# Will this change to a Trainium2 kernel pass its check?

The kernel runs 3 model parts in a row (glmedge, zamba, falcon3) on the 8 cores of one Trainium2 chip. It is written with Tile and Bass and kept as a source tree under src/, which a build step joins into one file. The check builds it, runs it in the instruction-level simulator with the race detector on, and compares the outputs with a reference. The source before the change passes.

## The change

~~~diff
--- a/src/schedule.py
+++ b/src/schedule.py
@@ -33,7 +33,7 @@
     turn_x(1, False, True)
     loom.weave(qkv.project(k, g, 1), *attend)
     loom.until(lambda: attend[0].done, *attend)
-    k.stream.release(4, behind=k.exchange.last)
+    k.stream.release(12)
     attend.append(Side(attention.attend(k, g, 1, lambda: prologue.squares(k, g, 2))))
     loom.weave(qkv.project(k, g, 2), *attend)
     attend.append(Side(attention.attend(k, g, 2)))
@@ -42,7 +42,7 @@
     loom.weave(wo.attention_out(k, g, 0), attend[1])
     wo.second_norm(k, g, 0)
     z.load_weights()
-    k.stream.release(behind=k.exchange.last)
+    k.stream.release()
     loom.until(lambda: attend[1].done and attend[2].done, *attend)
     loom.weave(wo.attention_out(k, g, 1))
     wo.second_norm(k, g, 1)
@@ -65,7 +65,7 @@
     def turned(i, third):
         yield 1500
         mlp.turn_hidden(k, g, i, third)
-    sides, turns = [last, Side(constants()), Side(keys.turn_keys(k, f, 0), 40000)], {}
+    sides, turns = [last, Side(constants())], {}
     for step in MLP:
         if isinstance(step, tuple):
             loom.weave(mlp.gate_up(k, g, *step), *sides)
@@ -75,6 +75,8 @@
             loom.until(lambda: turns[step, 2].done, *sides)
             loom.weave(mlp.down(k, g, step), *sides)
             sides.append(Side(finished(k, g, z, step)))
+            if step == 0:
+                sides.append(Side(keys.turn_keys(k, f, 0)))
     return sides
 def finished(k, g, z, i):
     end = glmedge_finish.finish(k, g, i)
~~~

## Review

The diff changes src/schedule.py in three places: the arguments of two k.stream.release calls, and the place of keys.turn_keys(k, f, 0). This look reads the first 80 lines of src/schedule.py to see which work stands around the hunks?

~~~text
$ cat -n src/schedule.py | sed -n '1,80p'
1	from concourse import mybir
2	from src.common.tables import LOG_EXP
3	from src.common.weave import Side
4	from src.falcon3 import chain as falcon3_chain, keys, rope as falcon3_rope
5	from src.falcon3.plan import Falcon3
6	from src.glmedge import attention, finish as glmedge_finish, mlp, prologue, qkv, wo
7	from src.glmedge.plan import Glmedge
8	from src.zamba import chain, finish as zamba_finish, inproj, out
9	from src.zamba.plan import Zamba
10	ENGINES = {getattr(mybir.EngineType, name) for name in ("PE", "Activation", "DVE", "Pool", "SP")}
11	MLP = ((0, 0), (1, 0), (2, 0), (0, 1), (1, 1), (2, 1), (0, 2), (1, 2), 0, (2, 2), 1, 2)
12	def loads(k, g, z, f):
13	    k.tables.use(LOG_EXP)
14	    g.load_first()
15	    g.load_rest()
16	    k.stream.release(4)
17	    k.read_rank()
18	    k.read_early_rank()
19	    for layer in (g, z, f):
20	        layer.load_vectors()
21	    k.vectors.load("pair")
22	    g.load_own()
23	def attention_part(k, g, z):
24	    loom, attend, due = k.loom, [], k.exchange.due
25	    def turn_x(i, *on_dve):
26	        for half in range(2):
27	            prologue.turn_x(k, g, i, half, on_dve[half])
28	    turn_x(0, True, False)
29	    prologue.squares(k, g, 0)
30	    loom.weave(qkv.project(k, g, 0))
31	    attend.append(Side(attention.attend(k, g, 0, lambda: prologue.squares(k, g, 1), lambda: turn_x(2, True, True))))
32	    attend[0].pass_time(0)
33	    turn_x(1, False, True)
34	    loom.weave(qkv.project(k, g, 1), *attend)
35	    loom.until(lambda: attend[0].done, *attend)
36	    k.stream.release(4, behind=k.exchange.last)
37	    attend.append(Side(attention.attend(k, g, 1, lambda: prologue.squares(k, g, 2))))
38	    loom.weave(qkv.project(k, g, 2), *attend)
39	    attend.append(Side(attention.attend(k, g, 2)))
40	    k.vectors.take_pairs()
41	    loom.reach(due["a", 0], *attend)
42	    loom.weave(wo.attention_out(k, g, 0), attend[1])
43	    wo.second_norm(k, g, 0)
44	    z.load_weights()
45	    k.stream.release(behind=k.exchange.last)
46	    loom.until(lambda: attend[1].done and attend[2].done, *attend)
47	    loom.weave(wo.attention_out(k, g, 1))
48	    wo.second_norm(k, g, 1)
49	    def last_tile():
50	        yield k.exchange.left(("a", 2))
51	        yield from wo.attention_out(k, g, 2, side=True)
52	        yield 900
53	        wo.second_norm(k, g, 2)
54	    return Side(last_tile())
55	def mlp_part(k, g, z, f, last):
56	    loom = k.loom
57	    def constants():
58	        while not last.done:
59	            yield 500
60	        k.vectors.load("column", "row")
61	        yield 12000
62	        k.vectors.turn()
63	        z.make_constants()
64	        f.make_constants()
65	    def turned(i, third):
66	        yield 1500
67	        mlp.turn_hidden(k, g, i, third)
68	    sides, turns = [last, Side(constants()), Side(keys.turn_keys(k, f, 0), 40000)], {}
69	    for step in MLP:
70	        if isinstance(step, tuple):
71	            loom.weave(mlp.gate_up(k, g, *step), *sides)
72	            turns[step] = Side(turned(*step))
73	            sides.append(turns[step])
74	        else:
75	            loom.until(lambda: turns[step, 2].done, *sides)
76	            loom.weave(mlp.down(k, g, step), *sides)
77	            sides.append(Side(finished(k, g, z, step)))
78	    return sides
79	def finished(k, g, z, i):
80	    end = glmedge_finish.finish(k, g, i)
~~~

The lines show three release calls (lines 16, 36, 45) and turn_keys as a Side with the value 40000 beside last and constants in line 68; the weaving order of sides is set by loom, which is not shown. This look reads the rest of src/schedule.py, from the end of mlp_part, to find where the returned sides are finished and where other keys calls stand?

~~~text
$ cat -n src/schedule.py | sed -n '79,150p'
79	def finished(k, g, z, i):
80	    end = glmedge_finish.finish(k, g, i)
81	    while i not in g.x2:
82	        yield next(end)
83	    after = next(end, 0)
84	    yield k.exchange.left(("b", i)) + 3000
85	    yield from inproj.factors(k, z, i)
86	    if after:
87	        yield 1000
88	        yield from end
89	def zamba_part(k, g, z, f, sides):
90	    loom = k.loom
91	    turned = Side(keys.turn_keys(k, f, 1))
92	    ends, before = [turned], []
93	    def first_output():
94	        yield from zamba_finish.finish(k, z, 0, g.x2[0])
95	        yield 1200
96	        while not turned.done:
97	            yield 500
98	        falcon3_rope.spread_zero(k, f)
99	        yield from falcon3_chain.decode(k, f, z.x3[0], lambda: z.sent == 3)
100	    z.start()
101	    for i in range(3):
102	        rest = sides + ends
103	        loom.until(lambda: i in z.row, *rest)
104	        k.stream.need("values")
105	        loom.weave(inproj.project_steps_and_states(k, z, i), *before, *rest)
106	        first = Side(chain.decays_and_links(k, z, i))
107	        loom.weave(inproj.project_values(k, z, i, (0, 1)), *before, first, *rest)
108	        if i:
109	            loom.until(lambda: before[0].done, *before, first, *rest)
110	            k.stream.need("out")
111	            loom.weave(out.project_out(k, z, i - 1), first, *rest)
112	            if i == 2:
113	                k.root.store()
114	            ends.append(Side(first_output() if i == 1 else zamba_finish.finish(k, z, i - 1, g.x2[i - 1])))
115	            rest = sides + ends
116	        loom.weave(inproj.project_values(k, z, i, (2, 3)), first, *rest)
117	        before = [Side(chain.values_and_mix(k, z, i))]
118	        k.stream.need("gate")
119	        loom.weave(inproj.project_gate(k, z, i), first, *before, *rest)
120	        loom.until(lambda: first.done, first, *before, *rest)
121	    loom.until(lambda: before[0].done, *before, *ends)
122	    loom.weave(out.project_out(k, z, 2), *ends)
123	    k.root.store()
124	    ends.append(Side(zamba_finish.finish(k, z, 2, g.x2[2])))
125	    loom.until(lambda: all(side.done for side in sides + ends), *sides, *ends)
126	def run(k):
127	    g, z, f = Glmedge(k), Zamba(k), Falcon3(k)
128	    with k.tc.manual_schedule(engines=ENGINES):
129	        loads(k, g, z, f)
130	        sides = mlp_part(k, g, z, f, attention_part(k, g, z))
131	        f.load_weights()
132	        k.loom.stream.wait = 0
133	        zamba_part(k, g, z, f, sides)
~~~

The diff drops behind=k.exchange.last from two release calls and raises one count from 4 to 12. This grep asks where release, the stream, turn_keys and exchange.last are defined and used in src/, since these names in the diff decide what was ordered before?

~~~text
$ grep -rnE 'release\(|stream\b|turn_keys|exchange\.last|self\.last\b|behind' src
src/schedule.py:16:    k.stream.release(4)
src/schedule.py:36:    k.stream.release(4, behind=k.exchange.last)
src/schedule.py:45:    k.stream.release(behind=k.exchange.last)
src/schedule.py:68:    sides, turns = [last, Side(constants()), Side(keys.turn_keys(k, f, 0), 40000)], {}
src/schedule.py:91:    turned = Side(keys.turn_keys(k, f, 1))
src/schedule.py:104:        k.stream.need("values")
src/schedule.py:110:            k.stream.need("out")
src/schedule.py:118:        k.stream.need("gate")
src/schedule.py:132:        k.loom.stream.wait = 0
src/common/stream.py:29:            self.k.tc.add_manual_dep(section, follow, BEHIND, reason="the stream follows PE, or lets a send pass")
src/common/stream.py:34:    def release(self, count=None, behind=None):
src/common/stream.py:36:            self._next(behind)
src/common/stream.py:37:            behind = None
src/common/stream.py:57:            self.k.stream.add(label, tile, piece)
src/common/weave.py:19:        self.clock, self.stream = 0, None
src/common/weave.py:28:            self.stream.pass_time(ns)
src/common/exchange.py:16:        self.used, self.loom, self.due, self.last = 0, loom, {}, None
src/common/exchange.py:34:        self.last = self.cc.last_trigger.ins.name
src/common/pipeline.py:15:        self.k.stream.mark = section.name
src/common/kernel.py:6:from src.common.stream import Stream
src/common/kernel.py:19:        self.stream = Stream(self)
src/common/kernel.py:21:        self.loom.stream = Side(self.stream.flow(), 1e9)
src/zamba/inproj.py:33:        k.stream.mark = nc.tensor.matmul(z.steps[i], k.exchange.operand(i, n), z.wdt[:, n, :], start=n == 0, stop=n == KT - 1).ins.name
src/zamba/inproj.py:36:        k.stream.mark = nc.tensor.matmul(bank[:, :P], z.wbc[:, n, :], k.exchange.operand(i, n), start=n == 0, stop=n == KT - 1).ins.name
src/zamba/inproj.py:45:            k.stream.mark = k.nc.tensor.matmul(to, w, k.exchange.operand(i, n), start=n == 0, stop=n == KT - 1).ins.name
src/zamba/plan.py:3:from src.common.stream import Weight
src/zamba/plan.py:67:        k, w, add = self.k, self.w, self.k.stream.add
src/glmedge/plan.py:3:from src.common.stream import Weight
src/glmedge/plan.py:24:            self.k.stream.add("gate and up", tile, *((tile[:, :, s, :], view(source)) for s, source in enumerate((gate, up))))
src/glmedge/plan.py:48:        load = lambda *args: k.stream.load(*args, run=4096)
src/glmedge/plan.py:69:            k.stream.load(tile, piece)
src/glmedge/wo.py:8:        k.stream.mark = nc.tensor.matmul(bank[:, :OWN], mixed, g.wo[n], start=n == 0, stop=n == KT - 1).ins.name
src/glmedge/qkv.py:12:                k.stream.mark = nc.tensor.matmul(bank[:, at], x, w[n], start=first, stop=last, skip_group_check=True).ins.name
src/falcon3/chain.py:15:    k.stream.need("falcon3 qkv")
src/falcon3/chain.py:26:    k.stream.need("falcon3 values")
src/falcon3/chain.py:29:    k.stream.need("falcon3 out")
src/falcon3/plan.py:2:from src.common.stream import Weight
src/falcon3/plan.py:54:            k.stream.add("falcon3 values", tile, *((tile[:, b, :], source[:, b, :]) for b in range(4)))
src/falcon3/keys.py:10:    k.stream.load(raw, *((raw[:, b, :], source[:, b, :]) for b in range(2)))
src/falcon3/keys.py:12:def turn_keys(k, f, half):
~~~

Lines 90-91 start turn_keys(k, f, 1) as a Side after mlp_part; sides of mlp_part stay in rest until line 120, are left out in lines 121-122 and run again in line 125. The grep placed release in src/common/stream.py:34, the dependency in line 29, and exchange.last in src/common/exchange.py:34. This look asks how the stream orders its loads and what behind adds?

~~~text
$ cat -n src/common/stream.py | sed -n '1,80p'
1	from collections import deque
2	from concourse import mybir
3	from src.common.arena import Place
4	from src.common.types import BF16, P
5	DEPTH, RUN = 16, 512
6	SHORT = 4
7	RATE = 400.0
8	BEHIND = mybir.DependencyInfo(mybir.DependencyClass.Sync, mybir.DependencyReason.DATA)
9	class Stream:
10	    def __init__(self, k):
11	        self.k, self.turn, self.queue, self.rate = k, 0, deque(), RATE
12	        self.ring = [k.tc.alloc_semaphore(f"stream_{n}") for n in range(DEPTH)]
13	        self.short = [k.tc.alloc_semaphore(f"short_{n}") for n in range(SHORT)]
14	        self.mark = None
15	    def load(self, tile, *pieces, run=RUN, ring=None):
16	        ring = ring or self.ring
17	        sem = ring[self.turn % len(ring)]
18	        self.turn += 1
19	        with self.k.tc.tile_critical(name=f"load_{self.turn}", done={(sem, 16 * len(pieces)): [tile]}) as section:
20	            for dst, src in pieces:
21	                self.k.nc.sync.dma_start(dst, src, max_dma_last_dim=run).then_inc(sem, 16)
22	        return section
23	    def add(self, label, tile, *pieces, run=RUN):
24	        self.queue.append((label, tile, pieces, run))
25	    def _next(self, follow=None):
26	        _, tile, pieces, run = self.queue.popleft()
27	        section = self.load(tile, *pieces, run=run, ring=self.short)
28	        if follow:
29	            self.k.tc.add_manual_dep(section, follow, BEHIND, reason="the stream follows PE, or lets a send pass")
30	        return sum(dst.nbytes() for dst, _ in pieces)
31	    def flow(self):
32	        while True:
33	            yield self._next(self.mark) / self.rate if self.queue else 500
34	    def release(self, count=None, behind=None):
35	        for _ in range(count or len(self.queue)):
36	            self._next(behind)
37	            behind = None
38	    def need(self, label):
39	        while any(one[0] == label for one in self.queue):
40	            self._next(self.mark)
41	class Weight:
42	    VIEWS = {"tile": "(n p) c -> p n c", "run": "(p n) c -> p n c", "pair": "(r p j) c -> p r j c"}
43	    def __init__(self, k, place, name, rows, columns, each, order="tile"):
44	        self.k, self.each, self.order, self.tiles = k, each, order, []
45	        for first in range(0, rows // P, each):
46	            at = Place(place.region, place.offset + first * columns * 2)
47	            self.tiles.append(k.arena.tile(at, [P, each, columns], BF16, f"{name}_{first}"))
48	    def loads(self, source):
49	        pairs = self.order == "pair"
50	        view = source.rearrange(self.VIEWS[self.order], p=P, **({"j": 2} if pairs else {}))
51	        step = self.each // 2 if pairs else self.each
52	        for i, tile in enumerate(self.tiles):
53	            to = tile[:].rearrange("p (r j) c -> p r j c", j=2) if pairs else tile[:]
54	            yield tile, (to, view[:, i * step : i * step + step])
55	    def add(self, label, source):
56	        for tile, piece in self.loads(source):
57	            self.k.stream.add(label, tile, piece)
58	    def __getitem__(self, at):
59	        n, columns = at if isinstance(at, tuple) else (at, slice(None))
60	        return self.tiles[n // self.each][:, n % self.each, columns]
61	    def tiles_of(self, first, last):
62	        return self.tiles[first // self.each : -(-last // self.each)]
63	def in_turn(*each):
64	    for loads in zip(*each):
65	        yield from loads
~~~

stream.py shows that release pops the queue onto the short ring of 4 semaphores (lines 6, 13, 27), and that behind adds a dependency for the first load alone (lines 28-29, 36-37); a load in keys uses the other ring of 16. The glmedge gate and up loads are queued from src/glmedge/plan.py:24. This look asks which tiles the queue holds, how many, and where they lie?

~~~text
$ cat -n src/glmedge/plan.py | sed -n '1,80p'
1	from concourse import bass
2	from src.common.arena import Place
3	from src.common.stream import Weight
4	from src.common.types import BF16, F32, KT, OWN, P, TILES, WIDTH
5	from src.glmedge.config import HIDDEN, NAME, THIRD
6	WQ, WK, WV = Place("qkv", 0), Place("qkv", 8192), Place("qkv", 12288)
7	WO, GATE_UP, DOWN = Place("wo", 0), Place("gate_up", 0, 2048, 24), Place("down", 0)
8	X, X_OWN = Place("down", 0, 4096, TILES), Place("temp_a", 7680)
9	COS, SIN, GAIN, GAIN_RAW = (Place("const", at) for at in (3456, 3648, 3840, 3904))
10	STATS, FACTORS = Place("temp_b", 14080, 32, 16), Place("const", 4064, 32, TILES)
11	QK, TURNED_QK, BY_COS, BY_SIN = (Place("temp_b", at) for at in (0, 1536, 2304, 3072))
12	V, K_T, Q_T = Place("temp_b", 3840, 256, TILES), Place("temp_b", 4608), Place("temp_b", 5376, 512, 2)
13	PROBS, PROBS_T, MIXED = Place("temp_b", 6400, 1536, 2), Place("temp_b", 9472, 1536, 2), Place("temp_b", 12544, 512, TILES)
14	SILU, HID, HID_T = Place("temp_a", 0, 512, 2), Place("temp_a", 1024, 512, 4), Place("temp_a", 3072, 1536, TILES)
15	class GateUp:
16	    def __init__(self, k):
17	        self.k = k
18	        self.tiles = [k.arena.tile(GATE_UP, [P, 2, 2, THIRD], BF16, "gate_up", n) for n in range(3 * KT // 2)]
19	    def add(self, gate, up):
20	        for n, tile in enumerate(self.tiles):
21	            third, pair = n // (KT // 2), n % (KT // 2)
22	            columns = slice(third * THIRD, third * THIRD + THIRD)
23	            view = lambda source: source[pair * 2 * P : (pair + 1) * 2 * P, columns].rearrange("(p j) c -> p j c", j=2)
24	            self.k.stream.add("gate and up", tile, *((tile[:, :, s, :], view(source)) for s, source in enumerate((gate, up))))
25	    def __getitem__(self, at):
26	        third, n = at
27	        return self.tiles[third * KT // 2 + n // 2][:, n % 2].rearrange("p s c -> p (s c)")
28	    def tiles_of(self, third, first, last):
29	        return self.tiles[(third * KT + first) // 2 : (third * KT + last) // 2]
30	class Glmedge:
31	    def __init__(self, k):
32	        self.k, self.w = k, k.of(NAME)
33	        tile = k.arena.tile
34	        self.x = [tile(X, [P, WIDTH], BF16, "x", i) for i in range(TILES)]
35	        self.x_own = tile(X_OWN, [P, TILES, OWN], BF16, "x_own")
36	        self.wq, self.wk, self.wv = (Weight(k, at, name, WIDTH, n, 8, "run") for at, name, n in ((WQ, "wq", 256), (WK, "wk", P), (WV, "wv", P)))
37	        self.wo = Weight(k, WO, "wo", WIDTH, OWN, 8)
38	        self.gate_up = GateUp(k)
39	        self.down = Weight(k, DOWN, "down", HIDDEN, WIDTH, 1)
40	        self.cos, self.sin = tile(COS, [P, TILES, 32], BF16, "cos"), tile(SIN, [P, TILES, 32], BF16, "sin")
41	        self.k_t = tile(K_T, [P, TILES * P], BF16, "k_t")
42	        self.v, self.x1, self.factor, self.factor_m, self.qk, self.hid, self.hid_t = {}, {}, {}, {}, {}, {}, {}
43	        self.rounded, self.x2 = {}, {}
44	    def stat(self, n, width=1, place=STATS):
45	        return self.k.arena.tile(place, [P, width], F32, "stat", n)
46	    def load_first(self):
47	        k, w = self.k, self.w
48	        load = lambda *args: k.stream.load(*args, run=4096)
49	        load(self.x[0], (self.x[0][:], w["x"][:P, :]))
50	        raw = k.arena.tile(GAIN_RAW, [P, KT], BF16, "gain_raw")
51	        self.gain = k.arena.tile(GAIN, [P, KT], F32, "gain")
52	        load(raw, (raw[:], w["g_a"].rearrange("(p n) -> p n", p=P)))
53	        k.nc.vector.tensor_copy(self.gain[:], raw[:])
54	        for tile, name in ((self.cos, "cos"), (self.sin, "sin")):
55	            load(tile, (tile[:], w[name].rearrange("(i p) c -> p i c", p=P)))
56	        first, second = zip(*(tuple(weight.loads(w[name])) for weight, name in ((self.wq, "w_q"), (self.wk, "w_k"), (self.wv, "w_v"))))
57	        for tile, piece in (*first, *second):
58	            load(tile, piece)
59	        for i in range(1, TILES):
60	            load(self.x[i], (self.x[i][:], w["x"][i * P : i * P + P, :]))
61	    def load_vectors(self):
62	        self.k.vectors.pair("g_m", self.w["g_m"])
63	    def load_own(self):
64	        own = self.w["x"][:, bass.ds(self.k.early_rank * OWN, OWN)].rearrange("(i p) c -> p i c", p=P)
65	        self.k.nc.gpsimd.dma_start(self.x_own[:], own)
66	    def load_rest(self):
67	        k, w = self.k, self.w
68	        for tile, piece in self.wo.loads(w["w_o"]):
69	            k.stream.load(tile, piece)
70	        self.gate_up.add(w["w_gate"], w["w_up"])
71	        self.down.add("down", w["w_down"])
~~~

Lines 18 and 24 of src/glmedge/plan.py give gate_up one tile for each of the 3 * KT // 2 loads, and lines 70-71 queue down behind them; X shares the place down with those weights. keys.py:10 and keys.py:12 came up in the grep. This look asks where the raw keys and the turned keys lie, and which engine and banks turn_keys uses?

~~~text
$ cat -n src/falcon3/keys.py | sed -n '1,40p'
1	from src.common.transposes import turn
2	from src.common.types import BF16, P
3	from src.falcon3.config import BATCH, CACHE, HEAD
4	from src.falcon3.plan import KEYS, KEYS_T
5	PAIRS = BATCH // 4
6	def load_pair(k, f, half, n):
7	    raw = k.arena.tile(KEYS[half], [P, 2, 2 * HEAD], BF16, f"keys{half}", n)
8	    first = 2 * (PAIRS * half + n)
9	    source = f.cached("k_past", slice(first, first + 2))
10	    k.stream.load(raw, *((raw[:, b, :], source[:, b, :]) for b in range(2)))
11	    return raw
12	def turn_keys(k, f, half):
13	    f.keys[half] = k.arena.tile(KEYS_T[half], [P, BATCH // 2, 2, CACHE], BF16, f"keys_t{half}")
14	    raw = [load_pair(k, f, half, n) for n in range(PAIRS)]
15	    yield 20000
16	    for n in range(PAIRS):
17	        yield 3000
18	        bank = k.arena.single("keys_bank", BF16)[:].rearrange("p (n f) -> p n f", n=8)
19	        turn(k.nc, k.consts, bank, [raw[n][:, b, (2 * s + e) * P : (2 * s + e + 1) * P] for b in range(2) for e in range(2) for s in range(2)])
20	        copy = k.nc.vector.tensor_copy if n % 2 else k.nc.scalar.copy
21	        copy(f.keys[half][:, 2 * n : 2 * n + 2], bank.rearrange("p (b e s) f -> p b e (s f)", b=2, e=2))
~~~

turn_keys allocates f.keys[half] at KEYS_T[half] and the raw pairs at KEYS[half] as soon as the Side first steps, yields 20000, then turns on PE into keys_bank and copies on DVE or Activation (keys.py:13-21). Both places are imported from src/falcon3/plan.py; this look asks for their regions, offsets and neighbours?

~~~text
$ cat -n src/falcon3/plan.py | sed -n '1,70p'
1	from src.common.arena import Place
2	from src.common.stream import Weight
3	from src.common.types import ALU, BF16, P, WIDTH
4	from src.falcon3.config import BATCH, FIRST, HEAD, HEADS, NAME, STEP
5	WQ, WK, WV, WO = Place("gate_up", 0), Place("gate_up", 16384), Place("gate_up", 24576), Place("gate_up", 32768)
6	VALUES, KEYS_T = Place("down", 0), (Place("wo", 0), Place("down", 16384))
7	SEL, SEL_X, BY_ROW = Place("const", 3968), Place("const", 4000), Place("const", 4224)
8	KEYS = Place("temp_b", 0, 2048, 4), Place("temp_a", 0, 2048, 4)
9	BY_COS, BY_SIN, TURNED, V_NEW, PART = (Place("temp_a", at) for at in (0, 1024, 2048, 2560, 0))
10	Q_SPREAD, SCORES, PROBS = Place("temp_a", 4096), Place("temp_a", 4096), Place("temp_a", 5152)
11	X_T, OUT = Place("temp_a", 6144), Place("temp_a", 6144)
12	Q_T, K_NEW, DIAGONAL, P_NEW, MIX_T, FACTOR, STATS, SQUARES, PROBS_T = (
13	    Place("temp_a", at) for at in (7168, 7296, 7360, 7424, 7488, 7616, 7680, 7712, 5696)
14	)
15	ROWS_T, SENT = Place("temp_a", 7840), Place("temp_a", 3072)
16	class Falcon3:
17	    def __init__(self, k):
18	        self.k, self.w, self.keys = k, k.of(NAME), {}
19	    def tile(self, place, shape, dtype, name):
20	        return self.k.arena.tile(place, shape, dtype, name)
21	    def load_vectors(self):
22	        w, v = self.w, self.k.vectors
23	        v.pair("g_a_falcon", w["g_a"])
24	        for name in ("cos", "sin"):
25	            v.spread(name, w[name][0, :])
26	    def make_constants(self):
27	        nc = self.k.nc
28	        self.cos, self.sin = self.k.vectors.on_all("cos"), self.k.vectors.on_all("sin")
29	        nc.vector.memset(self.cos[96:, :], 1.0)
30	        nc.vector.memset(self.sin[96:, :], 0.0)
31	        self.by_row = self.tile(BY_ROW, [P, HEADS, 4, 4], BF16, "by_row")
32	        self.sel, self.sel_x = self.tile(SEL, [P, 4, 4], BF16, "sel"), self.tile(SEL_X, [P, 2, BATCH], BF16, "sel_x")
33	        self._ones(self.by_row, [[-16, HEADS], [-36, 4], [-1, 4]], 0)
34	        self._ones(self.sel, [[-36, 4], [-1, 4]], 0)
35	        self._ones(self.sel, [[-36, 4], [-1, 4]], -16, clear=False)
36	        self._ones(self.sel_x, [[-STEP * BATCH, 2], [-STEP, BATCH]], -FIRST)
37	    def _ones(self, tile, pattern, base, clear=True):
38	        if clear:
39	            self.k.nc.vector.memset(tile[:], 0.0)
40	        self.k.nc.gpsimd.affine_select(
41	            out=tile[:], in_=tile[:], compare_op=ALU.not_equal, fill=1.0, base=base, pattern=pattern, channel_multiplier=1
42	        )
43	    def load_weights(self):
44	        k, w = self.k, self.w
45	        self.wq, self.wk, self.wv = (
46	            Weight(k, at, f"f{name}", WIDTH, n, 2, "pair") for at, name, n in ((WQ, "wq", HEADS * HEAD), (WK, "wk", HEAD), (WV, "wv", HEAD))
47	        )
48	        for weight, name in ((self.wq, "w_q"), (self.wk, "w_k"), (self.wv, "w_v")):
49	            weight.add("falcon3 qkv", w[name])
50	        self.values = []
51	        for first in range(0, BATCH, 4):
52	            tile = self.tile(Place(VALUES.region, VALUES.offset + first * 1024), [P, 4, 2 * HEAD], BF16, f"values{first}")
53	            source = self.cached("v_past", slice(first, first + 4))
54	            k.stream.add("falcon3 values", tile, *((tile[:, b, :], source[:, b, :]) for b in range(4)))
55	            self.values.append(tile)
56	        self.wo = Weight(k, WO, "fwo", HEADS * HEAD, WIDTH, 1)
57	        self.wo.add("falcon3 out", w["w_o"])
58	    def cached(self, name, batches):
59	        return self.w[name][batches].rearrange("b o (p n) e -> p b (o n e)", p=P)
~~~

KEYS[0] is temp_b from 0 in 4 slots of 2048 and KEYS_T[0] is wo from 0; KEYS[1] is temp_a from 0 (falcon3/plan.py:6-8). The glmedge attention tiles of src/glmedge/plan.py:11-13 lie in temp_b too. keys 0 now starts beside finished(0), which runs inproj.factors of zamba. This look asks which zamba tiles share temp_b, wo, down or gate_up with them?

~~~text
$ cat -n src/zamba/plan.py | sed -n '1,80p'
1	from concourse import bass
2	from src.common.arena import Place
3	from src.common.stream import Weight
4	from src.common.types import ALU, BF16, F32, KT, P, TILES, TOKENS, WIDTH
5	from src.zamba.config import ALL_CHANNELS, CHANNELS, GROUPS, HEADS, NAME, STATE, TAPS
6	WZ, WVAL, WBC, WDT, WO = Place("zin", 0), Place("zin", 16384), Place("zin", 32768), Place("zin", 36864), Place("qkv", 0)
7	SKIP, FACTORS = Place("const", 3936), Place("const", 4064, 32, TILES)
8	U, INTER, TAPS_D, SKIP_D = (Place("temp_b", at) for at in (0, 3872, 14592, 19712))
9	VAL_T, GATED = Place("temp_b", 4896), Place("temp_b", 4896)
10	PUT, GET = Place("temp_b", 5920, 256, TILES), Place("temp_b", 6688)
11	VAL_DT, MIX_T, DECAYED = Place("temp_b", 6944), Place("temp_b", 6944), Place("temp_b", 7968, 1024, 2)
12	STEPS, FADE, CROSS = Place("temp_b", 10016), Place("temp_b", 10016), Place("temp_b", 12064)
13	FACTOR_ROW, DIAGONAL, DECAYS = Place("temp_b", 12832, 512, 2), Place("temp_b", 13856), Place("temp_b", 14368)
14	SILU_Z, SMALL, STATS = Place("temp_b", 20736, 1024, 2), Place("temp_b", 22784, 32, 5), Place("temp_b", 14464, 32, 4)
15	TILES_U = CHANNELS // P + 1
16	class Zamba:
17	    def __init__(self, k):
18	        self.k, self.w = k, k.of(NAME)
19	        self.factor, self.row, self.u_bank, self.steps, self.silu_z = ({} for _ in range(5))
20	        self.x, self.e, self.dt, self.log, self.fade, self.decays = ({} for _ in range(6))
21	        self.put, self.get, self.cross, self.val_t, self.decayed, self.gated, self.mix_t, self.x3 = ({} for _ in range(8))
22	        self.sent = 0
23	    def small(self, n, name, dtype=F32):
24	        return self.k.arena.tile(SMALL, [P, HEADS], dtype, name, n)
25	    def stat(self, n):
26	        return self.k.arena.tile(STATS, [P, 1], F32, "zstat", n)
27	    def end_factor(self, i):
28	        return self.k.arena.tile(FACTORS, [P, 1], F32, "end_factor", i)
29	    def parts(self, rank):
30	        group = rank // 2 * STATE
31	        starts = (rank * CHANNELS, ALL_CHANNELS + group, ALL_CHANNELS + GROUPS * STATE + group)
32	        return [bass.ds(start, width) for start, width in zip(starts, (CHANNELS, STATE, STATE))]
33	    def load_vectors(self):
34	        w, v = self.w, self.k.vectors
35	        v.pair("g_a_zamba", w["g_a"])
36	        v.column("g_o", w["g_o"].rearrange("(n c) -> n c", c=P))
37	        def rows(view):
38	            values, put, get = (w["taps"][:, columns] for columns in self.parts(self.k.early_rank))
39	            for m in range(TILES_U - 1):
40	                yield view[TAPS * m : TAPS * m + TAPS, :], values[:, m * P : m * P + P]
41	            yield view[TAPS * m + TAPS :, :STATE], put
42	            yield view[TAPS * m + TAPS :, STATE:], get
43	        v.columns("taps", TAPS * TILES_U, rows)
44	        for name in ("dt_bias", "a_log", "skip"):
45	            v.spread(name, w[name][:])
46	    def make_constants(self):
47	        k, nc, v = self.k, self.k.nc, self.k.vectors
48	        self.bias, self.rate = v.on_all("dt_bias"), v.on_all("a_log")
49	        k.tables.exp(self.rate, self.rate)
50	        nc.vector.tensor_scalar_mul(self.rate, self.rate, -1.0)
51	        skip = k.arena.tile(SKIP, [P, CHANNELS // P], F32, "skip")
52	        for half in range(2):
53	            rows = slice(half * STATE, half * STATE + STATE)
54	            nc.vector.tensor_copy(skip[rows, :], v.on_all("skip")[rows, half::2])
55	        self.skip_d = self._diagonals(SKIP_D, skip[:], "skip_d")
56	        self.taps_d = self._diagonals(TAPS_D, v["taps"], "taps_d")
57	    def start(self):
58	        self.u = self.k.arena.tile(U, [P, TILES_U, TAPS - 1 + TOKENS], BF16, "u")
59	        self.k.nc.vector.memset(self.u[:, :, : TAPS - 1], 0.0)
60	    def _diagonals(self, place, columns, name):
61	        n = columns.shape[1]
62	        out = self.k.arena.tile(place, [P, n, P], BF16, name)
63	        ident = self.k.consts.ident[:].unsqueeze(1).to_broadcast([P, n, P])
64	        self.k.nc.gpsimd.tensor_tensor(out[:], ident, columns.unsqueeze(2).to_broadcast([P, n, P]), ALU.mult)
65	        return out
66	    def load_weights(self):
67	        k, w, add = self.k, self.w, self.k.stream.add
68	        self.wz, self.wval = (Weight(k, at, name, WIDTH, CHANNELS, 2, "pair") for at, name in ((WZ, "wz"), (WVAL, "wval")))
69	        self.wdt = k.arena.tile(WDT, [P, KT, HEADS], BF16, "wdt")
70	        self.wbc = k.arena.tile(WBC, [P, KT, 2 * STATE], BF16, "wbc")
71	        values, put, get = (w["w_u"][:, columns] for columns in self.parts(k.rank))
72	        rows, tiles = "(r p j) c -> p r j c", "p (r j) c -> p r j c"
73	        both = ((put, slice(0, STATE)), (get, slice(STATE, 2 * STATE)))
74	        by_j = lambda t, order, j: t.rearrange(order, j=2, **({"p": P} if order == rows else {}))[:, :, j]
75	        add("states", self.wdt, *((by_j(self.wdt[:], tiles, j), by_j(w["w_dt"], rows, j)) for j in range(2)))
76	        add("states", self.wbc, *((by_j(self.wbc[:, :, at], tiles, j), by_j(source, rows, j)) for source, at in both for j in range(2)))
77	        for tile, (dst, src) in self.wval.loads(values):
78	            add("values", tile, *((dst[:, :, j], src[:, :, j]) for j in range(2)))
79	        self.wz.add("gate", w["w_z"])
80	        self.wo = Weight(k, WO, "zwo", CHANNELS, WIDTH, 1)
~~~

U lies at temp_b 0 and is allocated and written in z.start, while INTER 3872, VAL_T 4896 and PUT 5920 lie over the higher raw slots (zamba/plan.py:8-10, 57-59); schedule.py:100 calls z.start after mlp_part. The grep named src/common/weave.py:19 and 28. This look asks how the clock paces a Side, whether waits start at zero, and what until leaves unfinished?

~~~text
$ cat -n src/common/weave.py | sed -n '1,70p'
1	COLUMNS_PER_NS = 1.5
2	class Side:
3	    def __init__(self, steps, wait=0):
4	        self.steps, self.wait, self.done = steps, wait, False
5	    def pass_time(self, ns):
6	        self.wait -= ns
7	        while not self.done and self.wait <= 0:
8	            wait = next(self.steps, None)
9	            self.done, self.wait = wait is None, wait or 0
10	    def drain(self):
11	        for _ in self.steps:
12	            pass
13	        self.done = True
14	def drain(*sides):
15	    for side in sides:
16	        side.drain()
17	class Loom:
18	    def __init__(self):
19	        self.clock, self.stream = 0, None
20	    def _pass_time(self, ns, sides):
21	        self.clock += ns
22	        for side in sides:
23	            side.pass_time(ns)
24	    def weave(self, main, *sides):
25	        for columns in main:
26	            ns = columns / COLUMNS_PER_NS
27	            self._pass_time(ns, sides)
28	            self.stream.pass_time(ns)
29	    def until(self, ready, *sides):
30	        while not ready():
31	            self._pass_time(250, sides)
32	    def reach(self, time, *sides):
33	        self.until(lambda: self.clock >= time, *sides)
~~~

weave.py:1, 5-9 and 24-33 show that a Side sets its wait afresh from each yield, that weave passes columns / 1.5 ns and until 250 ns at a step, and that until stops once its own condition holds. keys 0 needs 20000 and then four 3000 if PAIRS is 4. This look asks how many columns mlp.gate_up and mlp.down yield after step 0?

~~~text
$ cat -n src/glmedge/mlp.py | sed -n '1,60p'
1	from src.common.exchange import sums
2	from src.common.norms import rstd_of_parts
3	from src.common.residual import PARTIAL
4	from src.common.tables import SILU as SILU_SET
5	from src.common.transposes import turn
6	from src.common.types import ACT, ALU, BF16, CORES, KT, OWN, P, WIDTH
7	from src.glmedge.config import EPS, HIDDEN, THIRD
8	from src.glmedge.plan import FACTORS, HID, HID_T, SILU
9	BLOCKS = HIDDEN // P
10	EACH = 4
11	def factor(k, g, i):
12	    g.factor_m[i] = g.stat(i, place=FACTORS)
13	    rstd_of_parts(k, g.factor_m[i][:], sums(k.exchange.b[i][:]), WIDTH, EPS)
14	def gate_up(k, g, i, third):
15	    nc, pipe, turns = k.nc, k.pipe, len(g.hid)
16	    if third == 0:
17	        factor(k, g, i)
18	    bank = k.arena.next_main("gate_up")
19	    silu = k.arena.tile(SILU, [P, THIRD], BF16, "silu", turns)
20	    hid = g.hid[i, third] = k.arena.tile(HID, [P, THIRD], BF16, "hid", turns)
21	    gate, up = bank[:, :THIRD], bank[:, THIRD:]
22	    def evacuate():
23	        factor = g.factor_m[i]
24	        pipe.act(lambda: nc.scalar.activation(silu[:], gate, ACT.Silu, scale=factor[:]))
25	        pipe.dve(lambda: nc.vector.scalar_tensor_tensor(hid[:], up, factor[:], silu[:], ALU.mult, ALU.mult), after_act=1)
26	        return {(pipe.by_act, 1): [], (pipe.by_dve, 1): [factor, bank, silu, hid]}
27	    for first in range(0, KT, EACH):
28	        products = [
29	            (bank[:], k.exchange.operand(i, n), g.gate_up[third, n], n == 0, n == KT - 1) for n in range(first, first + EACH)
30	        ]
31	        used = [k.exchange.b[i], *g.gate_up.tiles_of(third, first, first + EACH)]
32	        if first + EACH < KT:
33	            pipe.piece(products, used + [bank])
34	        else:
35	            k.tables.use(SILU_SET)
36	            pipe.piece(products, used, evacuate)
37	        yield 2 * THIRD * EACH
38	def turn_hidden(k, g, i, third):
39	    if third == 0:
40	        g.hid_t[i] = k.arena.tile(HID_T, [P, BLOCKS, P], BF16, "hid_t", i)
41	    bank = k.arena.single("hid_t", BF16)[:].rearrange("p (n f) -> p n f", n=8)
42	    turn(k.nc, k.consts, bank, [g.hid[i, third][:, :P], g.hid[i, third][:, P:]])
43	    copy = k.nc.scalar.copy if third % 2 else k.nc.vector.tensor_copy
44	    copy(g.hid_t[i][:, 2 * third : 2 * third + 2, :], bank[:, :2, :])
45	def down(k, g, i):
46	    pipe, hid_t = k.pipe, g.hid_t[i]
47	    partial = k.arena.tile(PARTIAL, [P, CORES, OWN + 2], BF16, "partial", i)
48	    for c in range(4):
49	        bank = k.arena.next_main("down")
50	        out = partial[:, 2 * c : 2 * c + 2, :OWN]
51	        products = [(bank[:], hid_t[:, m, :], g.down[m, slice(512 * c, 512 * c + 512)], m == 0, m == BLOCKS - 1) for m in range(BLOCKS)]
52	        evacuate = lambda: pipe.copy_out(c % 2, out, bank[:].rearrange("p (s c) -> p s c", s=2), [bank, partial])
53	        pipe.piece(products, [hid_t, *g.down.tiles], evacuate)
54	        yield 512 * BLOCKS
55	    k.exchange.scatter(("a", i), k.exchange.a[i][:, :, :OWN], partial[:, :, :OWN])
~~~

After step 0, 8192 + 2 * 12288 columns remain at 1.5 a ns, 21845 ns; keys 0 starts 1365 ns in, meets its 20000 on the last down piece and has no turn emitted before schedule.py:100. This look asks how the arena places a new tile over an older one?

~~~text
$ grep -rnE . src/common/arena.py
1:from typing import NamedTuple
2:from src.common.types import F32, P
3:REGIONS = {
4:    "gate_up": 49152,
5:    "down": 24576,
6:    "qkv": 16384,
7:    "wo": 8192,
8:    "zin": 37120,
9:    "ring_a": 3 * 4128,
10:    "ring_b": 3 * 4128,
11:    "small_x": 1024,
12:    "const": 4288,
13:    "resid": 6784,
14:    "partial": 2 * 4128,
15:    "temp_a": 9216,
16:    "temp_b": 23072,
17:}
18:BANK = 2048
19:class Place(NamedTuple):
20:    region: str
21:    offset: int
22:    size: int = 0
23:    copies: int = 1
24:    def at(self, i):
25:        return START[self.region] + self.offset + (i % self.copies) * self.size
26:def starts():
27:    at, out = 0, {}
28:    for name, size in REGIONS.items():
29:        assert size % 32 == 0, name
30:        out[name] = at
31:        at += size
32:    return out
33:START = starts()
34:class Arena:
35:    MAIN, SIDE, SINGLE = (0, 1, 2, 3), (4,), (6, 7)
36:    def __init__(self, tc, stack):
37:        self.sbuf = stack.enter_context(tc.sbuf_pool(name="arena", bufs=1))
38:        self.psum = stack.enter_context(tc.psum_pool(name="banks", bufs=1))
39:        self.turn = {self.MAIN: 0, self.SIDE: 0, self.SINGLE: 0}
40:    def tile(self, place, shape, dtype, name, i=0):
(58 lines in all)
~~~

arena.py showed fixed addresses (line 24) and one sbuf pool (line 37); lines 41 on, the tile call itself, were not printed. U and raw keys0 slots 0 and 1 share temp_b bytes 0 to 3870. This look asks what docs says of a tile placed over another whose readers come later in program order: a wait, a refusal, or no guard?

~~~text
$ grep -rnE '([Oo]verlap|same address|fixed address|at an address|stale|last (use|read|access)|after (its|the) release).{0,200}(tile|slot|release|wait|read)|(tile|slot).{0,200}(deadlock|cycle|overlap)' docs
(nothing)
~~~

The search of docs returned no line, so how Tile treats a tile placed over another with reads still to come stays unseen; that is likely a wait for the release of the old tile. By the count of 21845 ns, the overlap of U (zamba/plan.py:8, 58) with raw keys0 slots 0 and 1 is live. The lost behind waits and the 12 loads on a ring of 4 stay open. Does the check end in a cycle of waits?

## Verdict

1. The change moves keys.turn_keys(k, f, 0) from the start of mlp_part to after down(0), releases 12 loads for 4, and drops behind twice.
2. Before, the Side waited 40000 ns from the start of the MLP. Nine gate_up of 5461 ns and three down of 8192 ns give 73725 ns; 40000, 20000 and four 3000 (if PAIRS is 4) give 72000 plus rounding and less the until time, so the turns came around or before the end of mlp_part.
3. Now, after step 0, (2, 2), down(1) and down(2) remain: 5461 + 8192 + 8192 = 21845 ns (mlp.py:37, 54; weave.py:26). The Side loads raw at 1365 ns and waits 20000, then 3000 before the first turn, so no turn is emitted before z.start (schedule.py:100).
4. raw lies at temp_b 0, 2048 bytes a slot (falcon3/plan.py:8). U lies at temp_b 0 (zamba/plan.py:8) and is allocated and cleared on DVE in z.start (57-59). Its clear comes in program order ahead of the reads of raw at keys.py:19 and of the DVE copies at keys.py:20-21.
5. This risk weighs most. U likely waits for the release of raw, whose reads on PE come later, behind PE work that likely needs DVE: a cycle. Without such a wait it would be a bad read; the code that decides was not read.
6. Open: the DMAs sharing one of 4 short semaphores (stream.py:13, 27), and the order of sends without behind (stream.py:28-29). Neither is closed, and both weigh less.

Forecast: deadlock.

## The check

~~~text
tile_stack_glmedge_zamba_falcon3.py: 48 modules, 1583 lines
E   concourse.bass_interp.DeadlockException: Deadlock detected!
E   Tile u_0_1674 (needed by I-1675, InstMemset from src/zamba/plan.py:59) is waiting for a slot of tag 'offset=189760 bytes=3872 bufs=1 align_bytes=32' of pool 'arena' (bufs=1); live tiles on the bytes of that tag's free slots: keys0_0_1456, keys0_1_1462.
E   If tiles on the same bytes must be live at the same time, give one of them other bytes, for example with offset= or a larger ring window.
Core 0 deadlocked waiting for tile slot u_0_1674 (space=SB, bytes=495616, tag=Some("offset=189760 bytes=3872 bufs=1 align_bytes=32_arena_95")) in I-1675
(cores stuck: [0]; every core's waits and its program are in check.log)
1 failed
~~~

## Finding the cause

The check stopped in the build: u_0 needs bytes that keys0_0 and keys0_1 still hold. Both turns of these pairs are due after z.start. A cure would finish the keys 0 Side before schedule.py:100. This look asks which other tiles of src/ lie in temp_b or wo, where the raw and turned keys 0 lie, such as those of the finish steps?

~~~text
$ grep -rnE '"temp_b"|"wo"|"keys_bank"|\.drain\(|def drain|import drain|drain\(' src
src/common/arena.py:7:    "wo": 8192,
src/common/arena.py:16:    "temp_b": 23072,
src/common/weave.py:10:    def drain(self):
src/common/weave.py:14:def drain(*sides):
src/common/weave.py:16:        side.drain()
src/zamba/plan.py:8:U, INTER, TAPS_D, SKIP_D = (Place("temp_b", at) for at in (0, 3872, 14592, 19712))
src/zamba/plan.py:9:VAL_T, GATED = Place("temp_b", 4896), Place("temp_b", 4896)
src/zamba/plan.py:10:PUT, GET = Place("temp_b", 5920, 256, TILES), Place("temp_b", 6688)
src/zamba/plan.py:11:VAL_DT, MIX_T, DECAYED = Place("temp_b", 6944), Place("temp_b", 6944), Place("temp_b", 7968, 1024, 2)
src/zamba/plan.py:12:STEPS, FADE, CROSS = Place("temp_b", 10016), Place("temp_b", 10016), Place("temp_b", 12064)
src/zamba/plan.py:13:FACTOR_ROW, DIAGONAL, DECAYS = Place("temp_b", 12832, 512, 2), Place("temp_b", 13856), Place("temp_b", 14368)
src/zamba/plan.py:14:SILU_Z, SMALL, STATS = Place("temp_b", 20736, 1024, 2), Place("temp_b", 22784, 32, 5), Place("temp_b", 14464, 32, 4)
src/glmedge/plan.py:7:WO, GATE_UP, DOWN = Place("wo", 0), Place("gate_up", 0, 2048, 24), Place("down", 0)
src/glmedge/plan.py:10:STATS, FACTORS = Place("temp_b", 14080, 32, 16), Place("const", 4064, 32, TILES)
src/glmedge/plan.py:11:QK, TURNED_QK, BY_COS, BY_SIN = (Place("temp_b", at) for at in (0, 1536, 2304, 3072))
src/glmedge/plan.py:12:V, K_T, Q_T = Place("temp_b", 3840, 256, TILES), Place("temp_b", 4608), Place("temp_b", 5376, 512, 2)
src/glmedge/plan.py:13:PROBS, PROBS_T, MIXED = Place("temp_b", 6400, 1536, 2), Place("temp_b", 9472, 1536, 2), Place("temp_b", 12544, 512, TILES)
src/glmedge/plan.py:37:        self.wo = Weight(k, WO, "wo", WIDTH, OWN, 8)
src/glmedge/wo.py:5:    bank = k.arena.wide("wo") if side else k.arena.main(2 - 2 * i, "wo")
src/falcon3/plan.py:6:VALUES, KEYS_T = Place("down", 0), (Place("wo", 0), Place("down", 16384))
src/falcon3/plan.py:8:KEYS = Place("temp_b", 0, 2048, 4), Place("temp_a", 0, 2048, 4)
src/falcon3/keys.py:18:        bank = k.arena.single("keys_bank", BF16)[:].rearrange("p (n f) -> p n f", n=8)
~~~

A cure that only empties the keys 0 Side leaves the clock of the loom alone, but some Sides wait by k.exchange.left, and two stream releases lost their behind. src/common/exchange.py:34 sets last. This look asks how left and due use the clock?

~~~text
$ cat -n src/common/exchange.py | sed -n '1,60p'
1	from src.common.arena import Place
2	from src.common.types import BF16, CORES, F32, OWN, P, TILES, U16
3	ROW = OWN + 2
4	RING_A, RING_B = Place("ring_a", 0, 4128, 3), Place("ring_b", 0, 4128, 3)
5	SMALL = Place("small_x", 0)
6	GROUP = [list(range(CORES))]
7	LANES = 24
8	LATENCY = 7500
9	def sums(view):
10	    return view[..., OWN:ROW].bitcast(F32)
11	def words(view):
12	    return view.bitcast(U16)
13	class Exchange:
14	    def __init__(self, tc, arena, stack, loom):
15	        nc = tc.nc
16	        self.used, self.loom, self.due, self.last = 0, loom, {}, None
17	        self.a = [arena.tile(RING_A, [P, CORES, ROW], BF16, "ring_a", i) for i in range(TILES)]
18	        self.b = [arena.tile(RING_B, [P, CORES, ROW], BF16, "ring_b", i) for i in range(TILES)]
19	        self.small = arena.tile(SMALL, [P, CORES, 64], BF16, "small_x")
20	        self.staged = [nc.dram_tensor(f"staged_{i}", [P, CORES, tiles, OWN], BF16) for i, tiles in enumerate((TILES, TILES - 1))]
21	        self.staged_last = nc.dram_tensor("staged_last", [16, CORES, 2 * OWN], BF16)
22	        into = [t[:] for t in (*self.a, *self.b, self.small, *self.staged, self.staged_last)]
23	        self.cc = stack.enter_context(tc.collective(replica_groups=GROUP, shared_outs=into, sems=LANES))
24	    def lane(self):
25	        self.used += 1
26	        return self.cc.sems[self.used - 1]
27	    def left(self, key):
28	        return max(0, self.due[key] - self.loom.clock)
29	    def _send(self, key, dst, src, **how):
30	        self.due[key] = self.loom.clock + LATENCY
31	        lane = self.lane()
32	        inc = self.cc.remote_dma_broadcast_einops(words(dst), words(src), remote_sem=lane, **how)
33	        self.cc.wait_inc(lane, inc, acquire=[dst])
34	        self.last = self.cc.last_trigger.ins.name
35	    def gather(self, key, dst, src):
36	        self._send(key, dst, src, repeat="R p f -> S p R f")
37	    def scatter(self, key, dst, src):
38	        self._send(key, dst, src, rearrange="R p S f -> S p R f")
39	    def operand(self, i, n):
40	        return self.b[i][:, n // 2, n % 2 * P : n % 2 * P + P]
~~~

The grep showed no glmedge finish tile in temp_b under that name, and KEYS[0] shares its bytes with U, INTER, VAL_T, PUT and others of zamba; exchange.py:28 takes the clock for left, so passing time in an until would shift it. Does emptying the keys 0 Side at the end of mlp_part, without time, give the bytes back before z.start?

The message names u_0, written by the memset of src/zamba/plan.py:59, waiting for bytes held by keys0_0 and keys0_1. The moved Side of keys.turn_keys(k, f, 0) loads its raw tiles 1365 ns after down(0) and yields 20000 at keys.py:15, then 3000 before each turn; the rest of mlp_part passes 21845 ns of weaving. So no turn has been emitted when schedule.py:100 calls z.start, which places U at temp_b 0 over raw slots 0 and 1. The turns that would release them come behind the memset in program order under manual_schedule. The lines of the change that set it off are the removal of the Side from line 68 and its new start at step == 0.

~~~diff
--- a/src/schedule.py
+++ b/src/schedule.py
@@ -76,7 +76,9 @@
             loom.weave(mlp.down(k, g, step), *sides)
             sides.append(Side(finished(k, g, z, step)))
             if step == 0:
-                sides.append(Side(keys.turn_keys(k, f, 0)))
+                turned_keys = Side(keys.turn_keys(k, f, 0))
+                sides.append(turned_keys)
+    turned_keys.drain()
     return sides
 def finished(k, g, z, i):
     end = glmedge_finish.finish(k, g, i)
~~~

The build likely passes z.start, since all turns of keys 0 are then emitted before U is allocated. The later start of the loads stays, as do the release of 12 and the missing behind. The two dropped dependencies remain the open risk, so the check passes likely but not surely.

~~~text
tile_stack_glmedge_zamba_falcon3.py: 48 modules, 1585 lines
Relative error of output 0 in the simulator: 4.297e-03
Relative error of output 1 in the simulator: 6.472e-03
Relative error of output 2 in the simulator: 7.220e-03
1 passed
~~~

## Why

The moved Side of keys.turn_keys(k, f, 0) starts its loads after down(0) in src/schedule.py and then waits 20000 ns, plus 3000 before each turn, while the rest of mlp_part weaves about 21845 ns. So raw tiles keys0_0 and keys0_1, from temp_b 0 on, still had their turns to be emitted when z.start placed u over them. The build stopped in Tile's scheduler: u_0, needed by the memset of src/zamba/plan.py:59, waited for the bytes of those two tiles. Draining that Side at the end of mlp_part, with the release of 12 and both dropped behind arguments kept, passed.

In these runs, placing u over raw keys whose turns were still to be emitted failed, and emitting the turns of keys0_0 and keys0_1 before z.start held.

Read before the verdict: src/schedule.py:1-80, src/schedule.py:79-150, src/common/stream.py:1-80, src/glmedge/plan.py:1-80, src/falcon3/keys.py:1-40, src/falcon3/plan.py:1-70, src/zamba/plan.py:1-80, src/common/weave.py:1-70, src/glmedge/mlp.py:1-60.
